# Will this change to a Trainium2 kernel pass its check?

The kernel runs 3 model parts in a row (glmedge, zamba, falcon3) on the 8 cores of one Trainium2 chip. It is written with Tile and Bass and kept as a source tree under src/, which a build step joins into one file. The check builds it, runs it in the instruction-level simulator with the race detector on, and compares the outputs with a reference. The source before the change passes.

## The change

~~~diff
--- a/src/common/kernel.py
+++ b/src/common/kernel.py
@@ -1,6 +1,7 @@
 from src.common.arena import Arena
 from src.common.consts import Consts
 from src.common.exchange import Exchange
+from src.common.pipeline import Pipeline
 from src.common.root import Root
 from src.common.stream import Stream
 from src.common.tables import Tables
@@ -16,6 +17,7 @@
         self.root = Root(self)
         self.tables = Tables(self.nc)
         self.stream = Stream(self)
+        self.pipe = Pipeline(self)
         self.loom.stream = Side(self.stream.flow(), 26000)
         self.vectors = Vectors(self)
         self.early_rank = self.nc.gpsimd.partition_id()
--- /dev/null
+++ b/src/common/pipeline.py
@@ -0,0 +1,27 @@
+class Pipeline:
+    def __init__(self, k):
+        self.k, self.nc, self.turn = k, k.nc, 0
+        self.filled, self.by_act, self.by_dve = (k.tc.alloc_semaphore(f"pipe_{name}") for name in ("filled", "by_act", "by_dve"))
+    def piece(self, products, used, evacuate=None):
+        self.turn += 1
+        done = {}
+        with self.k.tc.tile_critical(name=f"pipe_{self.turn}", done=done) as section:
+            for bank, stationary, moving, first, last in products:
+                matmul = self.nc.tensor.matmul(bank, stationary, moving, start=first, stop=last)
+            matmul.then_inc(self.filled, 1)
+            done[self.filled, 1] = used
+            if evacuate:
+                done |= evacuate()
+        self.k.stream.mark = section.name
+    def act(self, emit):
+        self.nc.scalar.wait_ge(self.filled, 1)
+        emit().then_inc(self.by_act, 1)
+    def dve(self, emit, after_act=0):
+        self.nc.vector.wait_ge(self.filled, 1)
+        if after_act:
+            self.nc.vector.wait_ge(self.by_act, after_act)
+        emit().then_inc(self.by_dve, 1)
+    def copy_out(self, on_dve, out, bank, finished):
+        (self.dve if on_dve else self.act)(lambda: (self.nc.vector.tensor_copy if on_dve else self.nc.scalar.copy)(out, bank))
+        return {(self.by_dve if on_dve else self.by_act, 1): finished}
+
--- a/src/common/stream.py
+++ b/src/common/stream.py
@@ -23,7 +23,7 @@
         _, tile, pieces, run = self.queue.popleft()
         section = self.load(tile, *pieces, run=run)
         if self.mark:
-            self.k.tc.add_manual_dep(section, self.mark.ins.name, BEHIND, reason="the stream follows PE")
+            self.k.tc.add_manual_dep(section, self.mark, BEHIND, reason="the stream follows PE")
         return sum(dst.nbytes() for dst, _ in pieces)
     def flow(self):
         while True:
@@ -51,6 +51,8 @@
     def __getitem__(self, at):
         n, columns = at if isinstance(at, tuple) else (at, slice(None))
         return self.tiles[n // self.each][:, n % self.each, columns]
+    def tiles_of(self, first, last):
+        return self.tiles[first // self.each : -(-last // self.each)]
 def in_turn(*each):
     for loads in zip(*each):
         yield from loads
--- a/src/common/tables.py
+++ b/src/common/tables.py
@@ -3,17 +3,17 @@
 class Tables:
     def __init__(self, nc):
         self.nc, self.loaded = nc, None
-    def _use(self, name):
+    def use(self, name):
         if self.loaded != name:
             self.nc.scalar.preload_act_table_set(name)
             self.loaded = name
     def exp(self, out, in_, **how):
-        self._use(LOG_EXP)
+        self.use(LOG_EXP)
         self.nc.scalar.activation(out, in_, ACT.Exp, **how)
     def log(self, out, in_, **how):
-        self._use(LOG_EXP)
+        self.use(LOG_EXP)
         self.nc.scalar.activation(out, in_, ACT.Ln, **how)
     def silu(self, out, in_, **how):
-        self._use(SILU)
+        self.use(SILU)
         self.nc.scalar.activation(out, in_, ACT.Silu, **how)
 
--- a/src/glmedge/mlp.py
+++ b/src/glmedge/mlp.py
@@ -1,30 +1,43 @@
 from src.common.exchange import sums
 from src.common.norms import rstd_of_parts
 from src.common.residual import PARTIAL
+from src.common.tables import SILU as SILU_SET
 from src.common.transposes import turn
-from src.common.types import ALU, BF16, CORES, KT, OWN, P, TILES, WIDTH
+from src.common.types import ACT, ALU, BF16, CORES, KT, OWN, P, TILES, WIDTH
 from src.glmedge.config import EPS, HIDDEN
 from src.glmedge.plan import FACTORS, HID, HID_T, SILU
 HALF, BLOCKS = HIDDEN // 2, HIDDEN // P
+EACH = 4
 def factor(k, g, i):
     yield k.exchange.left(("b", i))
     g.factor[i] = g.stat(i, place=FACTORS)
     rstd_of_parts(k, g.factor[i][:], sums(k.exchange.b[i][:]), WIDTH, EPS)
 def gate_up(k, g, i, halves):
-    nc = k.nc
-    banks = [[k.arena.main(2 * half + n, "gate_up") for n in range(2)] for half in halves]
-    for n in range(KT):
-        x = k.exchange.operand(i, n)
-        for half, bank in zip(halves, banks):
-            at = slice(half * HALF, half * HALF + HALF)
-            for to, w in zip(bank, (g.gate, g.up)):
-                k.stream.mark = nc.tensor.matmul(to[:, :HALF], x, w[n, at], start=n == 0, stop=n == KT - 1)
-        yield 2 * HALF * len(halves)
-    for half, (gate, up) in zip(halves, banks):
-        silu = k.arena.tile(SILU, [P, HALF], BF16, "silu", half)
-        k.tables.silu(silu[:], gate[:, :HALF], scale=g.factor[i][:])
-        hid = g.hid[i, half] = k.arena.tile(HID, [P, HALF], BF16, "hid", half)
-        nc.vector.scalar_tensor_tensor(hid[:], up[:, :HALF], g.factor[i][:], silu[:], ALU.mult, ALU.mult)
+    nc, pipe, factor = k.nc, k.pipe, g.factor[i]
+    banks = {half: [k.arena.main(2 * half + n, "gate_up") for n in range(2)] for half in halves}
+    silu = {half: k.arena.tile(SILU, [P, HALF], BF16, "silu", half) for half in halves}
+    for half in halves:
+        g.hid[i, half] = k.arena.tile(HID, [P, HALF], BF16, "hid", 2 * i + half)
+    def evacuate():
+        for count, half in enumerate(halves, 1):
+            gate, up = banks[half]
+            pipe.act(lambda: nc.scalar.activation(silu[half][:], gate[:, :HALF], ACT.Silu, scale=factor[:]))
+            out = g.hid[i, half][:]
+            pipe.dve(lambda: nc.vector.scalar_tensor_tensor(out, up[:, :HALF], factor[:], silu[half][:], ALU.mult, ALU.mult), after_act=count)
+        finished = [factor, *(t for half in halves for t in (*banks[half], silu[half], g.hid[i, half]))]
+        return {(pipe.by_act, len(halves)): [], (pipe.by_dve, len(halves)): finished}
+    for first in range(0, KT, EACH):
+        products = [
+            (bank[:, :HALF], k.exchange.operand(i, n), w[n, slice(half * HALF, half * HALF + HALF)], n == 0, n == KT - 1)
+            for n in range(first, first + EACH) for half in halves for bank, w in zip(banks[half], (g.gate, g.up))
+        ]
+        used = [k.exchange.b[i], *(t for w in (g.gate, g.up) for t in w.tiles_of(first, first + EACH))]
+        if first + EACH < KT:
+            pipe.piece(products, used + [bank for half in halves for bank in banks[half]])
+        else:
+            k.tables.use(SILU_SET)
+            pipe.piece(products, used, evacuate)
+        yield 2 * HALF * len(halves) * EACH
 def turn_hidden(k, g, i, half):
     if half == 0:
         g.hid_t[i] = k.arena.tile(HID_T, [P, BLOCKS, P], BF16, "hid_t", i)
@@ -34,15 +47,14 @@
     (k.nc.scalar.copy if half else k.nc.vector.tensor_copy)(to, bank[:, : BLOCKS // 2, :])
     yield HALF
 def down(k, g, i):
-    nc = k.nc
+    pipe, hid_t = k.pipe, g.hid_t[i]
     partial = k.arena.tile(PARTIAL, [P, CORES, OWN + 2], BF16, "partial", i)
     for c in range(4):
         bank = k.arena.main(2 + c % 2 if c < 2 or i == TILES - 1 else c % 2, "down")
-        for m in range(BLOCKS):
-            w = g.down[m, slice(512 * c, 512 * c + 512)]
-            k.stream.mark = nc.tensor.matmul(bank[:], g.hid_t[i][:, m, :], w, start=m == 0, stop=m == BLOCKS - 1)
-            yield 512
-        copy = nc.vector.tensor_copy if c % 2 else nc.scalar.copy
-        copy(partial[:, 2 * c : 2 * c + 2, :OWN], bank[:].rearrange("p (s c) -> p s c", s=2))
+        out = partial[:, 2 * c : 2 * c + 2, :OWN]
+        products = [(bank[:], hid_t[:, m, :], g.down[m, slice(512 * c, 512 * c + 512)], m == 0, m == BLOCKS - 1) for m in range(BLOCKS)]
+        evacuate = lambda: pipe.copy_out(c % 2, out, bank[:].rearrange("p (s c) -> p s c", s=2), [bank, partial])
+        pipe.piece(products, [hid_t, *g.down.tiles], evacuate)
+        yield 512 * BLOCKS
     k.exchange.scatter(("a", i), k.exchange.a[i][:, :, :OWN], partial[:, :, :OWN])
 
--- a/src/glmedge/plan.py
+++ b/src/glmedge/plan.py
@@ -11,7 +11,7 @@
 QK, TURNED_QK, BY_COS, BY_SIN = (Place("temp_b", at) for at in (0, 1536, 2304, 3072))
 V, K_T, Q_T = Place("temp_b", 3840, 256, TILES), Place("temp_b", 4608), Place("temp_b", 5376, 512, 2)
 PROBS, PROBS_T, MIXED = Place("temp_b", 6400, 1536, 2), Place("temp_b", 9472, 1536, 2), Place("temp_b", 12544, 512, TILES)
-SILU, HID, HID_T = Place("temp_a", 0, 768, 2), Place("temp_a", 1536, 768, 2), Place("temp_a", 3072, 1536, 2)
+SILU, HID, HID_T = Place("temp_a", 0, 768, 2), Place("temp_a", 1536, 768, 4), Place("temp_a", 4608, 1536, 2)
 AT_ONCE = 16
 class Glmedge:
     def __init__(self, k):
--- a/src/glmedge/qkv.py
+++ b/src/glmedge/qkv.py
@@ -7,7 +7,7 @@
         x = k.exchange.operand(i, n)
         for at, w in ((slice(0, 256), g.wq), (slice(256, 384), g.wk), (slice(384, 512), g.wv)):
             first, last = n == 0 and at.start == 0, n == KT - 1 and at.stop == 512
-            k.stream.mark = nc.tensor.matmul(bank[:, at], x, w[n], start=first, stop=last, skip_group_check=True)
+            k.stream.mark = nc.tensor.matmul(bank[:, at], x, w[n], start=first, stop=last, skip_group_check=True).ins.name
         yield 512
     g.qk[i] = k.arena.tile(QK, [P, 384], F32, "qk", i)
     nc.scalar.activation(g.qk[i][:], bank[:, :384], ACT.Copy, scale=g.factor[i][:])
--- a/src/glmedge/wo.py
+++ b/src/glmedge/wo.py
@@ -5,7 +5,7 @@
     bank = k.arena.wide("wo") if side else k.arena.pair("wo")[0]
     for n in range(KT):
         mixed = k.exchange.a[i][:, n // 2, n % 2 * P : n % 2 * P + P]
-        k.stream.mark = nc.tensor.matmul(bank[:, :OWN], mixed, g.wo[n], start=n == 0, stop=n == KT - 1)
+        k.stream.mark = nc.tensor.matmul(bank[:, :OWN], mixed, g.wo[n], start=n == 0, stop=n == KT - 1).ins.name
         if not side:
             yield OWN
     rounded = k.arena.tile(ROUNDED, [P, OWN], BF16, "x1_bf16", i)
--- a/src/zamba/inproj.py
+++ b/src/zamba/inproj.py
@@ -27,10 +27,10 @@
     bank = z.u_bank[i][1]
     z.steps[i] = bank[:, P : P + HEADS]
     for n in range(KT):
-        k.stream.mark = nc.tensor.matmul(z.steps[i], k.exchange.operand(i, n), z.wdt[:, n, :], start=n == 0, stop=n == KT - 1)
+        k.stream.mark = nc.tensor.matmul(z.steps[i], k.exchange.operand(i, n), z.wdt[:, n, :], start=n == 0, stop=n == KT - 1).ins.name
         yield 50
     for n in range(KT):
-        k.stream.mark = nc.tensor.matmul(bank[:, :P], z.wbc[:, n, :], k.exchange.operand(i, n), start=n == 0, stop=n == KT - 1)
+        k.stream.mark = nc.tensor.matmul(bank[:, :P], z.wbc[:, n, :], k.exchange.operand(i, n), start=n == 0, stop=n == KT - 1).ins.name
         yield P
     to_tokens(k, z, i, z.row[i], slice(TILES_U - 1, TILES_U))
 def project_values(k, z, i, tiles):
@@ -39,7 +39,7 @@
         for n in range(KT):
             w = z.wval[n, m * P : m * P + P]
             to = bank[:, m * P : m * P + P]
-            k.stream.mark = k.nc.tensor.matmul(to, w, k.exchange.operand(i, n), start=n == 0, stop=n == KT - 1)
+            k.stream.mark = k.nc.tensor.matmul(to, w, k.exchange.operand(i, n), start=n == 0, stop=n == KT - 1).ins.name
             yield P
     if m == TILES_U - 2:
         to_tokens(k, z, i, z.row[i], slice(0, TILES_U - 1))
@@ -47,7 +47,7 @@
     bank = k.arena.main(2, "z")
     for n in range(KT):
         to = bank[:, :CHANNELS]
-        k.stream.mark = k.nc.tensor.matmul(to, k.exchange.operand(i, n), z.wz[n], start=n == 0, stop=n == KT - 1)
+        k.stream.mark = k.nc.tensor.matmul(to, k.exchange.operand(i, n), z.wz[n], start=n == 0, stop=n == KT - 1).ins.name
         yield CHANNELS
     z.silu_z[i] = k.arena.tile(SILU_Z, [P, CHANNELS], BF16, "silu_z", i)
     k.tables.silu(z.silu_z[i][:], bank[:, :CHANNELS], scale=z.factor[i][:])
--- a/src/zamba/out.py
+++ b/src/zamba/out.py
@@ -20,7 +20,7 @@
         bank, copy = k.arena.main(2 + c % 2, "zout"), (nc.vector.tensor_copy if c % 2 else nc.scalar.copy)
         for m in range(4):
             w = z.wo[m, slice(512 * c, 512 * c + 512)]
-            k.stream.mark = nc.tensor.matmul(bank[:], mix_t[:, m, :], w, start=m == 0, stop=m == 3)
+            k.stream.mark = nc.tensor.matmul(bank[:], mix_t[:, m, :], w, start=m == 0, stop=m == 3).ins.name
             yield 512
         copy(partial[:, 2 * c : 2 * c + 2, :OWN], bank[:].rearrange("p (s c) -> p s c", s=2))
     k.exchange.scatter(("a", i), k.exchange.a[i][:], partial[:])
~~~

## Review

The change adds src/common/pipeline.py, which wraps matmuls in tile_critical sections with manual semaphores, gives HID four copies in temp_a and moves HID_T within temp_a from 3072 to 4608. Which files does src/ hold, so that the other side of each access can be opened?

~~~text
$ wc -l src/*
    1 src/NAME
  206 src/build.py
   61 src/common/arena.py
   31 src/common/consts.py
   39 src/common/exchange.py
   25 src/common/kernel.py
   10 src/common/norms.py
   28 src/common/residual.py
   36 src/common/root.py
   11 src/common/softmax.py
    7 src/common/spec.py
   56 src/common/stream.py
   18 src/common/tables.py
    4 src/common/transposes.py
   12 src/common/types.py
   49 src/common/vectors.py
   33 src/common/weave.py
   34 src/falcon3/chain.py
   10 src/falcon3/config.py
   19 src/falcon3/finish.py
   27 src/falcon3/handover.py
   21 src/falcon3/keys.py
   38 src/falcon3/mix.py
   20 src/falcon3/out.py
   59 src/falcon3/plan.py
   25 src/falcon3/qkv.py
   36 src/falcon3/rope.py
   29 src/falcon3/scores.py
   36 src/glmedge/attention.py
   11 src/glmedge/config.py
   15 src/glmedge/finish.py
   47 src/glmedge/mlp.py
   63 src/glmedge/plan.py
   29 src/glmedge/prologue.py
   15 src/glmedge/qkv.py
   29 src/glmedge/rope.py
   18 src/glmedge/wo.py
   18 src/main.py
  123 src/schedule.py
   26 src/zamba/chain.py
   11 src/zamba/config.py
   19 src/zamba/conv.py
   31 src/zamba/decay.py
   22 src/zamba/finish.py
   53 src/zamba/inproj.py
   13 src/zamba/link.py
   37 src/zamba/mix.py
   26 src/zamba/out.py
   78 src/zamba/plan.py
 1665 total
~~~

The file list of src/ was printed, with src/glmedge/mlp.py at 47 lines. What does the present mlp.py do with the banks, silu, hid and hid_t tiles, and which instructions carry g.factor?

~~~text
$ cat -n src/glmedge/mlp.py | sed -n '1,47p'
1	from src.common.exchange import sums
2	from src.common.norms import rstd_of_parts
3	from src.common.residual import PARTIAL
4	from src.common.transposes import turn
5	from src.common.types import ALU, BF16, CORES, KT, OWN, P, TILES, WIDTH
6	from src.glmedge.config import EPS, HIDDEN
7	from src.glmedge.plan import FACTORS, HID, HID_T, SILU
8	HALF, BLOCKS = HIDDEN // 2, HIDDEN // P
9	def factor(k, g, i):
10	    yield k.exchange.left(("b", i))
11	    g.factor[i] = g.stat(i, place=FACTORS)
12	    rstd_of_parts(k, g.factor[i][:], sums(k.exchange.b[i][:]), WIDTH, EPS)
13	def gate_up(k, g, i, halves):
14	    nc = k.nc
15	    banks = [[k.arena.main(2 * half + n, "gate_up") for n in range(2)] for half in halves]
16	    for n in range(KT):
17	        x = k.exchange.operand(i, n)
18	        for half, bank in zip(halves, banks):
19	            at = slice(half * HALF, half * HALF + HALF)
20	            for to, w in zip(bank, (g.gate, g.up)):
21	                k.stream.mark = nc.tensor.matmul(to[:, :HALF], x, w[n, at], start=n == 0, stop=n == KT - 1)
22	        yield 2 * HALF * len(halves)
23	    for half, (gate, up) in zip(halves, banks):
24	        silu = k.arena.tile(SILU, [P, HALF], BF16, "silu", half)
25	        k.tables.silu(silu[:], gate[:, :HALF], scale=g.factor[i][:])
26	        hid = g.hid[i, half] = k.arena.tile(HID, [P, HALF], BF16, "hid", half)
27	        nc.vector.scalar_tensor_tensor(hid[:], up[:, :HALF], g.factor[i][:], silu[:], ALU.mult, ALU.mult)
28	def turn_hidden(k, g, i, half):
29	    if half == 0:
30	        g.hid_t[i] = k.arena.tile(HID_T, [P, BLOCKS, P], BF16, "hid_t", i)
31	    bank = k.arena.single("hid_t", BF16)[:].rearrange("p (n f) -> p n f", n=8)
32	    turn(k.nc, k.consts, bank, [g.hid[i, half][:, m * P : m * P + P] for m in range(BLOCKS // 2)])
33	    to = g.hid_t[i][:, half * BLOCKS // 2 : (half + 1) * BLOCKS // 2, :]
34	    (k.nc.scalar.copy if half else k.nc.vector.tensor_copy)(to, bank[:, : BLOCKS // 2, :])
35	    yield HALF
36	def down(k, g, i):
37	    nc = k.nc
38	    partial = k.arena.tile(PARTIAL, [P, CORES, OWN + 2], BF16, "partial", i)
39	    for c in range(4):
40	        bank = k.arena.main(2 + c % 2 if c < 2 or i == TILES - 1 else c % 2, "down")
41	        for m in range(BLOCKS):
42	            w = g.down[m, slice(512 * c, 512 * c + 512)]
43	            k.stream.mark = nc.tensor.matmul(bank[:], g.hid_t[i][:, m, :], w, start=m == 0, stop=m == BLOCKS - 1)
44	            yield 512
45	        copy = nc.vector.tensor_copy if c % 2 else nc.scalar.copy
46	        copy(partial[:, 2 * c : 2 * c + 2, :OWN], bank[:].rearrange("p (s c) -> p s c", s=2))
47	    k.exchange.scatter(("a", i), k.exchange.a[i][:, :, :OWN], partial[:, :, :OWN])
~~~

plan.py gives temp_a the SILU, HID and HID_T places. Hazards so far: stale semaphore counts between pieces, temp_a neighbours, a tile missing from done, mark types. Where do the docs treat done?

~~~text
$ grep -rnE 'tile_critical|done=' docs
(library or docs, not printed)
~~~

plan.py of glmedge puts HID_T into temp_a at 3072 now, and the change puts it at 4608 with HID in four copies. Which other places of src/ lie in temp_a, or in the partial and const regions that the sections also write or read?

~~~text
$ grep -rnE '"(temp_a|partial|const)"' src
src/common/arena.py:13:    "const": 4288,
src/common/arena.py:15:    "partial": 2 * 4128,
src/common/arena.py:16:    "temp_a": 9216,
src/common/consts.py:4:AT = {name: Place("const", 256 * i) for i, name in enumerate(("ident", "upto", "after", "ones", "hide"))}
src/common/consts.py:5:EPSILONS = Place("const", 256 * len(AT))
src/common/vectors.py:4:RAW, TURNED, ROW, SPREAD = Place("const", 1344), Place("const", 1600), Place("const", 1728), Place("const", 2304)
src/common/vectors.py:5:PAIRS_RAW, PAIRS = Place("const", 4160), Place("const", 4192)
src/common/residual.py:8:PARTIAL, TOTAL = Place("partial", 0, 4128, 2), Place("temp_a", 8192)
src/zamba/plan.py:7:SKIP = Place("const", 3936)
src/glmedge/mlp.py:38:    partial = k.arena.tile(PARTIAL, [P, CORES, OWN + 2], BF16, "partial", i)
src/glmedge/plan.py:9:COS, SIN, GAIN, GAIN_RAW = (Place("const", at) for at in (3456, 3648, 3840, 3904))
src/glmedge/plan.py:10:STATS, FACTORS = Place("temp_b", 14080, 32, 16), Place("const", 4064, 32, TILES)
src/glmedge/plan.py:14:SILU, HID, HID_T = Place("temp_a", 0, 768, 2), Place("temp_a", 1536, 768, 2), Place("temp_a", 3072, 1536, 2)
src/falcon3/plan.py:7:SEL, SEL_X, BY_ROW = Place("const", 3968), Place("const", 4000), Place("const", 4224)
src/falcon3/plan.py:8:KEYS = Place("temp_b", 0, 2048, 4), Place("temp_a", 0, 2048, 4)
src/falcon3/plan.py:9:BY_COS, BY_SIN, TURNED, V_NEW, PART = (Place("temp_a", at) for at in (0, 1024, 2048, 2560, 0))
src/falcon3/plan.py:10:Q_SPREAD, SCORES, PROBS = Place("temp_a", 4096), Place("temp_a", 4096), Place("temp_a", 5152)
src/falcon3/plan.py:11:X_T, OUT = Place("temp_a", 6144), Place("temp_a", 6144)
src/falcon3/plan.py:13:    Place("temp_a", at) for at in (7168, 7296, 7360, 7424, 7488, 7616, 7680, 7712, 5696)
src/falcon3/plan.py:15:ROWS_T, SENT = Place("temp_a", 7840), Place("temp_a", 3072)
~~~

In which order does src/schedule.py weave the generators of gate_up, turn_hidden and down with the other chains?

~~~text
$ cat -n src/schedule.py | sed -n '1,80p'
1	from concourse import mybir
2	from src.common.weave import Side, drain
3	from src.falcon3 import chain as falcon3_chain, keys, rope as falcon3_rope
4	from src.falcon3.plan import Falcon3
5	from src.glmedge import attention, finish as glmedge_finish, mlp, prologue, qkv, wo
6	from src.glmedge.plan import Glmedge
7	from src.zamba import chain, finish as zamba_finish, inproj, out
8	from src.zamba.plan import Zamba
9	ENGINES = {getattr(mybir.EngineType, name) for name in ("PE", "Activation", "DVE", "Pool", "SP")}
10	def loads(k, g, z, f):
11	    g.load_first()
12	    g.load_rest()
13	    for layer in (g, z, f):
14	        layer.load_vectors()
15	def attention_part(k, g):
16	    loom, due = k.loom, k.exchange.due
17	    loom.weave(prologue.first_norm(k, g, 0))
18	    attend = []
19	    for i in range(3):
20	        norm = Side(prologue.first_norm(k, g, i + 1) if i < 2 else iter(()))
21	        loom.weave(qkv.project(k, g, i), norm, *attend)
22	        drain(norm)
23	        if i == 0:
24	            g.load_own()
25	            k.vectors.load()
26	        attend.append(Side(attention.attend(k, g, i)))
27	    loom.until(lambda: attend[1].done, *attend)
28	    loom.reach(due["a", 0], *attend)
29	    k.vectors.turn()
30	    loom.weave(wo.attention_out(k, g, 0), attend[2])
31	    norm = Side(wo.second_norm(k, g, 0))
32	    loom.until(lambda: norm.done, norm, attend[2])
33	    loom.reach(due["a", 1], attend[2])
34	    loom.weave(wo.attention_out(k, g, 1), attend[2])
35	    norm = Side(wo.second_norm(k, g, 1))
36	    loom.until(lambda: norm.done and attend[2].done, norm, attend[2])
37	    def last_tile():
38	        yield k.exchange.left(("a", 2))
39	        yield from wo.attention_out(k, g, 2, side=True)
40	        yield from wo.second_norm(k, g, 2)
41	        yield from mlp.factor(k, g, 2)
42	    return Side(last_tile())
43	def mlp_part(k, g, z, f, last):
44	    loom = k.loom
45	    first, second = Side(mlp.factor(k, g, 0)), Side(mlp.factor(k, g, 1))
46	    loom.until(lambda: first.done, first, last)
47	    k.stream.need("gate and up")
48	    loom.weave(mlp.gate_up(k, g, 0, (0, 1)), second, last)
49	    k.read_rank()
50	    z.load_weights()
51	    loom.until(lambda: last.done and second.done, second, last)
52	    z.make_constants()
53	    f.make_constants()
54	    sides, keys_0 = [], Side(keys.turn_keys(k, f, 0), 8000)
55	    for i in range(3):
56	        if i < 2:
57	            loom.weave(mlp.gate_up(k, g, i + 1, (0,)), keys_0, *sides)
58	        else:
59	            drain(keys_0)
60	            z.start()
61	            loom.until(lambda: 0 in z.row, *sides)
62	            k.stream.need("states")
63	            loom.weave(inproj.project_steps_and_states(k, z, 0), *sides)
64	        k.stream.need("down")
65	        loom.weave(mlp.turn_hidden(k, g, i, 0))
66	        loom.weave(mlp.turn_hidden(k, g, i, 1))
67	        loom.weave(mlp.down(k, g, i), *sides)
68	        sides.append(Side(finished(k, g, z, i), 3000 if i < 2 else 0))
69	        if i < 2:
70	            loom.weave(mlp.gate_up(k, g, i + 1, (1,)), keys_0, *sides)
71	    return sides
72	def finished(k, g, z, i):
73	    end = glmedge_finish.finish(k, g, i)
74	    while i not in g.x2:
75	        yield next(end)
76	    after = next(end, 0)
77	    yield k.exchange.left(("b", i)) + (8000, 9000, 5000)[i]
78	    yield from inproj.factors(k, z, i)
79	    if after:
80	        yield 1000
~~~

temp_a also holds TOTAL at 8192 in residual.py and falcon3's places, and schedule.py weaves keys.turn_keys with gate_up. How does a section with done treat shared counts?

~~~text
$ cat -n docs/trainium-docs/programming-models/02-tile.md | sed -n '112,170p'
(library or docs, not printed)
~~~

The diff shows stream.py as the reader of mark, through mark.ins.name, with a section as the waiting side. How does stream.py share its semaphores, what does BEHIND mean, and does the section object there resemble what the change calls section.name?

~~~text
$ cat -n src/common/stream.py | sed -n '1,56p'
1	from collections import deque
2	from concourse import mybir
3	from src.common.arena import Place
4	from src.common.types import BF16, P
5	DEPTH, RUN = 16, 512
6	RATE = 190.0
7	BEHIND = mybir.DependencyInfo(mybir.DependencyClass.Sync, mybir.DependencyReason.DATA)
8	class Stream:
9	    def __init__(self, k):
10	        self.k, self.turn, self.queue = k, 0, deque()
11	        self.ring = [k.tc.alloc_semaphore(f"stream_{n}") for n in range(DEPTH)]
12	        self.mark = None
13	    def load(self, tile, *pieces, run=RUN):
14	        sem = self.ring[self.turn % DEPTH]
15	        self.turn += 1
16	        with self.k.tc.tile_critical(name=f"load_{self.turn}", done={(sem, 16 * len(pieces)): [tile]}) as section:
17	            for dst, src in pieces:
18	                self.k.nc.sync.dma_start(dst, src, max_dma_last_dim=run).then_inc(sem, 16)
19	        return section
20	    def add(self, label, tile, *pieces, run=RUN):
21	        self.queue.append((label, tile, pieces, run))
22	    def _next(self):
23	        _, tile, pieces, run = self.queue.popleft()
24	        section = self.load(tile, *pieces, run=run)
25	        if self.mark:
26	            self.k.tc.add_manual_dep(section, self.mark.ins.name, BEHIND, reason="the stream follows PE")
27	        return sum(dst.nbytes() for dst, _ in pieces)
28	    def flow(self):
29	        while True:
30	            yield self._next() / RATE if self.queue else 500
31	    def need(self, label):
32	        while any(one[0] == label for one in self.queue):
33	            self._next()
34	class Weight:
35	    VIEWS = {"tile": "(n p) c -> p n c", "run": "(p n) c -> p n c", "pair": "(r p j) c -> p r j c"}
36	    def __init__(self, k, place, name, rows, columns, each, order="tile"):
37	        self.k, self.each, self.order, self.tiles = k, each, order, []
38	        for first in range(0, rows // P, each):
39	            at = Place(place.region, place.offset + first * columns * 2)
40	            self.tiles.append(k.arena.tile(at, [P, each, columns], BF16, f"{name}_{first}"))
41	    def loads(self, source):
42	        pairs = self.order == "pair"
43	        view = source.rearrange(self.VIEWS[self.order], p=P, **({"j": 2} if pairs else {}))
44	        step = self.each // 2 if pairs else self.each
45	        for i, tile in enumerate(self.tiles):
46	            to = tile[:].rearrange("p (r j) c -> p r j c", j=2) if pairs else tile[:]
47	            yield tile, (to, view[:, i * step : i * step + step])
48	    def add(self, label, source):
49	        for tile, piece in self.loads(source):
50	            self.k.stream.add(label, tile, piece)
51	    def __getitem__(self, at):
52	        n, columns = at if isinstance(at, tuple) else (at, slice(None))
53	        return self.tiles[n // self.each][:, n % self.each, columns]
54	def in_turn(*each):
55	    for loads in zip(*each):
56	        yield from loads
~~~

The change lists exchange.b[i] in done for the stationary operand and scatters partial after the last piece of down. Is operand(i, n) a view of b[i], and how does the scatter read partial?

~~~text
$ cat -n src/common/exchange.py | sed -n '1,39p'
1	from src.common.arena import Place
2	from src.common.types import BF16, CORES, F32, OWN, P, TILES, U16
3	ROW = OWN + 2
4	RING_A, RING_B = Place("ring_a", 0, 4128, 3), Place("ring_b", 0, 4128, 3)
5	SMALL = Place("small_x", 0)
6	GROUP = [list(range(CORES))]
7	LANES = 24
8	LATENCY = 7000
9	def sums(view):
10	    return view[..., OWN:ROW].bitcast(F32)
11	def words(view):
12	    return view.bitcast(U16)
13	class Exchange:
14	    def __init__(self, tc, arena, stack, loom):
15	        nc = tc.nc
16	        self.used, self.loom, self.due = 0, loom, {}
17	        self.a = [arena.tile(RING_A, [P, CORES, ROW], BF16, "ring_a", i) for i in range(TILES)]
18	        self.b = [arena.tile(RING_B, [P, CORES, ROW], BF16, "ring_b", i) for i in range(TILES)]
19	        self.small = arena.tile(SMALL, [P, CORES, 64], BF16, "small_x")
20	        self.staged = [nc.dram_tensor(f"staged_{i}", [P, CORES, tiles, OWN], BF16) for i, tiles in enumerate((TILES, TILES - 1))]
21	        self.staged_last = nc.dram_tensor("staged_last", [16, CORES, 2 * OWN], BF16)
22	        into = [t[:] for t in (*self.a, *self.b, self.small, *self.staged, self.staged_last)]
23	        self.cc = stack.enter_context(tc.collective(replica_groups=GROUP, shared_outs=into, sems=LANES))
24	    def lane(self):
25	        self.used += 1
26	        return self.cc.sems[self.used - 1]
27	    def left(self, key):
28	        return max(0, self.due[key] - self.loom.clock)
29	    def _send(self, key, dst, src, **how):
30	        self.due[key] = self.loom.clock + LATENCY
31	        lane = self.lane()
32	        inc = self.cc.remote_dma_broadcast_einops(words(dst), words(src), remote_sem=lane, **how)
33	        self.cc.wait_inc(lane, inc, acquire=[dst])
34	    def gather(self, key, dst, src):
35	        self._send(key, dst, src, repeat="R p f -> S p R f")
36	    def scatter(self, key, dst, src):
37	        self._send(key, dst, src, rearrange="R p S f -> S p R f")
38	    def operand(self, i, n):
39	        return self.b[i][:, n // 2, n % 2 * P : n % 2 * P + P]
~~~

Page 02-tile.md lines 147 to 168 showed that, for a semaphore listed in done=, the count at entry is added to the body's own wait_ge and an increment waits until the count of the section before is complete; exchange.operand is a view of b[i]. Line 168 begins a list of duties. Which remaining duties does the change miss?

~~~text
$ cat -n docs/trainium-docs/programming-models/02-tile.md | sed -n '170,215p'
(library or docs, not printed)
~~~

Lines 170 to 180 of 02-tile.md put no unmet duty on counts so far. HID_T copy 1 now spans 6144 to 7680, while falcon3's X_T begins at 6144. schedule.py lines 43 to 71 showed gate_up(i+1,(0,)) traced before turn_hidden(i). What follows line 80, where the kernel's parts are put together, and does a manual schedule fix engine orders?

~~~text
$ cat -n src/schedule.py | sed -n '80,123p'
80	        yield 1000
81	        yield from end
82	def zamba_part(k, g, z, f, sides):
83	    loom = k.loom
84	    turned = Side(keys.turn_keys(k, f, 1))
85	    ends, before = [turned], None
86	    def first_output():
87	        yield from zamba_finish.finish(k, z, 0, g.x2[0])
88	        yield 3000
89	        while not turned.done:
90	            yield 500
91	        falcon3_rope.spread_zero(k, f)
92	        yield from falcon3_chain.decode(k, f, z.x3[0])
93	    for i in range(3):
94	        rest = sides + ends
95	        if i:
96	            loom.until(lambda: i in z.row, *rest)
97	            loom.weave(inproj.project_steps_and_states(k, z, i), *filter(None, [before]), *rest)
98	        first = Side(chain.decays_and_links(k, z, i))
99	        k.stream.need("values")
100	        loom.weave(inproj.project_values(k, z, i, (0, 1)), *filter(None, [before]), first, *rest)
101	        if before:
102	            loom.until(lambda: before.done, before, first, *rest)
103	            k.stream.need("out")
104	            loom.weave(out.project_out(k, z, i - 1), first, *rest)
105	            ends.append(Side(first_output() if i == 1 else zamba_finish.finish(k, z, i - 1, g.x2[i - 1])))
106	            rest = sides + ends
107	        loom.weave(inproj.project_values(k, z, i, (2, 3)), first, *rest)
108	        before = Side(chain.values_and_mix(k, z, i))
109	        k.stream.need("gate")
110	        loom.weave(inproj.project_gate(k, z, i), first, before, *rest)
111	        loom.until(lambda: first.done, first, before, *rest)
112	    loom.until(lambda: before.done, before, *ends)
113	    loom.weave(out.project_out(k, z, 2), *ends)
114	    k.root.store()
115	    ends.append(Side(zamba_finish.finish(k, z, 2, g.x2[2])))
116	    loom.until(lambda: all(side.done for side in sides + ends), *sides, *ends)
117	def run(k):
118	    g, z, f = Glmedge(k), Zamba(k), Falcon3(k)
119	    with k.tc.manual_schedule(engines=ENGINES):
120	        loads(k, g, z, f)
121	        sides = mlp_part(k, g, z, f, attention_part(k, g))
122	        f.load_weights()
123	        zamba_part(k, g, z, f, sides)
~~~

schedule.py line 119 shows manual_schedule over five engines, so a section that waits for a tile freed by work traced later on one of its own engines is a risk; falcon3's temp_a takers sit in late chains. keys_0 runs woven with the gate_up pieces: which memory and banks does turn_keys touch, and through which queue are its keys loaded?

~~~text
$ cat -n src/falcon3/keys.py | sed -n '1,21p'
1	from src.common.transposes import turn
2	from src.common.types import BF16, P
3	from src.falcon3.config import BATCH, CACHE, HEAD
4	from src.falcon3.plan import KEYS, KEYS_T
5	PAIRS = BATCH // 4
6	def load_pair(k, f, half, n):
7	    raw = k.arena.tile(KEYS[half], [P, 2, 2 * HEAD], BF16, f"keys{half}", n)
8	    first = 2 * (PAIRS * half + n)
9	    source = f.cached("k_past", slice(first, first + 2))
10	    k.stream.load(raw, *((raw[:, b, :], source[:, b, :]) for b in range(2)))
11	    return raw
12	def turn_keys(k, f, half):
13	    f.keys[half] = k.arena.tile(KEYS_T[half], [P, BATCH // 2, 2, CACHE], BF16, f"keys_t{half}")
14	    raw = [load_pair(k, f, half, n) for n in range(PAIRS)]
15	    yield 15000
16	    for n in range(PAIRS):
17	        yield 3000
18	        bank = k.arena.single("keys_bank", BF16)[:].rearrange("p (n f) -> p n f", n=8)
19	        turn(k.nc, k.consts, bank, [raw[n][:, b, (2 * s + e) * P : (2 * s + e + 1) * P] for b in range(2) for e in range(2) for s in range(2)])
20	        copy = k.nc.vector.tensor_copy if n % 2 else k.nc.scalar.copy
21	        copy(f.keys[half][:, 2 * n : 2 * n + 2], bank.rearrange("p (b e s) f -> p b e (s f)", b=2, e=2))
~~~

For half 0, keys.py takes KEYS[0] in temp_b, KEYS_T[0] and a single bank for each pair. Counts, slots and temp_a bytes have been followed; the library's handling of matmul completion within a section was read in no line and stays open. Does the changed kernel pass?

## Verdict

1. The change puts gate_up and down into sections with done= lists. Before, Tile ordered PE, ACT and DVE there; now waits on filled and by_act do inside a body, and by_dve is incremented and listed in done, with no wait on it in a body.
2. Counts: by 02-tile.md line 157, for a semaphore listed in done=, Tile raises each wait_ge of the body by the value counted when the section is entered and holds an increment until the count of the section before is complete. Each emit increments once; DVE waits for by_act at count before it reads silu[half]. The listed values match.
3. Lists: operand is a view of b[i] (exchange.py 39). Weights, banks, factor, silu, hid, hid_t and partial are listed, the evacuated ones at the last value.
4. Slots: manual_schedule (schedule.py 119) keeps traced order on each listed engine, and gate_up(i+1,(0,)) precedes turn_hidden(i) (lines 57, 65). With two hid copies a section would need memory freed by later work; index 2*i+half over four copies meets readers traced earlier.
5. temp_a: HID ends at 1536+4*768=4608, HID_T at 4608+2*1536=7680, below TOTAL at 8192. The falcon3 tiles there are taken in later chains; turn_keys(0) uses temp_b.
6. The table load precedes the section.
7. Mark: stream.py gives the section to add_manual_dep as an instruction, the change reads section.name from it, and by line 178 of 02-tile.md a Sync add_manual_dep onto a section with done= waits for its listed values, but can miss other work. Weightiest risk: a cycle through slots, closed in 4. Open: completion order of earlier matmuls behind one increment, likely in order.

Forecast: passes.

## The check

~~~text
tile_stack_glmedge_zamba_falcon3.py: 48 modules, 1550 lines
Relative error of output 0 in the simulator: 4.297e-03
Relative error of output 1 in the simulator: 6.472e-03
Relative error of output 2 in the simulator: 7.220e-03
1 passed
~~~

## What the pass rests on

The check passed with relative errors of 4.297e-03, 6.472e-03 and 7.220e-03. The slot cycle weighed most: does the build still find an order when HID has two copies?

The four copies of HID in src/glmedge/plan.py keep hid[1, 0] off the bytes of hid[0, 0]. gate_up(1, (0,)) is traced before turn_hidden(0, 0), and manual_schedule keeps PE in that order. With two copies, index 2 falls on copy 0, so the last section of gate_up(1, (0,)) needs the slot that the PE transposes of turn_hidden(0, 0) free, and these stand behind the same section's matmuls on PE. The scheduler likely issues a section as one unit, so the build should report a deadlock on a tile slot.

~~~diff
--- a/src/glmedge/plan.py
+++ b/src/glmedge/plan.py
@@ -11,7 +11,7 @@
 QK, TURNED_QK, BY_COS, BY_SIN = (Place("temp_b", at) for at in (0, 1536, 2304, 3072))
 V, K_T, Q_T = Place("temp_b", 3840, 256, TILES), Place("temp_b", 4608), Place("temp_b", 5376, 512, 2)
 PROBS, PROBS_T, MIXED = Place("temp_b", 6400, 1536, 2), Place("temp_b", 9472, 1536, 2), Place("temp_b", 12544, 512, TILES)
-SILU, HID, HID_T = Place("temp_a", 0, 768, 2), Place("temp_a", 1536, 768, 4), Place("temp_a", 4608, 1536, 2)
+SILU, HID, HID_T = Place("temp_a", 0, 768, 2), Place("temp_a", 1536, 768, 2), Place("temp_a", 4608, 1536, 2)
 AT_ONCE = 16
 class Glmedge:
     def __init__(self, k):
~~~

Likely a deadlock at the build: Tile's scheduler should stop because a gate_up section waits for the slot of an earlier hid tile, whose release waits for transposes that stand behind that section on PE.

~~~text
tile_stack_glmedge_zamba_falcon3.py: 48 modules, 1550 lines
E   concourse.bass_interp.DeadlockException: Deadlock detected!
E   Tile hid_2_985 (needed by I-3957, InstRemoteWaitInc from src/common/pipeline.py:8) is waiting for a slot of tag 'offset=182080 bytes=768 bufs=1 align_bytes=32' of pool 'arena' (bufs=1); all of that tag's slots are held by hid_0_804.
E   If the tiles on a line above must be live at the same time, raise bufs= for their tag or give some of them another tag.
E   If tiles on the same bytes must be live at the same time, give one of them other bytes, for example with offset= or a larger ring window.
Core 0 deadlocked waiting for tile slot hid_2_985 (space=SB, bytes=98304, tag=Some("offset=182080 bytes=768 bufs=1 align_bytes=32_arena_95")) in I-3957
(cores stuck: [0]; every core's waits and its program are in check.log)
1 failed
~~~

## Why

In src/glmedge/mlp.py the change puts the last matmuls of gate_up and the DVE write of hid into one tile_critical section. schedule.py traces gate_up(1, (0,)) before turn_hidden(0, 0), whose transposes read hid[0, 0], under a manual_schedule that includes PE. Four HID copies in plan.py, indexed by 2 * i + half, give hid[1, 0] other bytes than hid[0, 0], and the check passed. With two, the build stopped in Tile's scheduler: hid_2, needed at pipeline.py line 8, where the section opens, waited for the slot that hid_0 held. The message does not name the transposes, and the runs do not isolate the counts, done lists or mark. Two HID copies held before the change, where an instruction outside any section wrote hid; two failed with that write and the last matmuls in one section, and four held there.

Read before the verdict: src/glmedge/mlp.py:1-47, src/schedule.py:1-80, docs/trainium-docs/programming-models/02-tile.md:112-170, src/common/stream.py:1-56, src/common/exchange.py:1-39, docs/trainium-docs/programming-models/02-tile.md:170-215, src/schedule.py:80-123, src/falcon3/keys.py:1-21.
